# Will this change to a Trainium2 kernel pass its check?

The kernel runs 3 model parts in a row (tinystar, lstm, stablelm) on the 8 cores of one Trainium2 chip. It is written with Tile and Bass and kept as a source tree under src/, which a build step joins into one file. The check builds it, runs it in the instruction-level simulator with the race detector on, and compares the outputs with a reference. The source before the change passes.

## The change

~~~diff
--- a/src/common/norm.py
+++ b/src/common/norm.py
@@ -22,7 +22,7 @@
     nc = k.nc
     for i in range(n):
         s = source(i)
-        if i % 3 == 2:
+        if i % 2:
             nc.scalar.activation(out=out[:, i, :], in_=ps[:, s * P : (s + 1) * P], func=ACT.Identity, scale=gain[:, i : i + 1], bias=bias[:, i : i + 1])
             continue
         k.mark = nc.vector.tensor_scalar(out=out[:, i, :], in0=ps[:, s * P : (s + 1) * P], scalar1=gain[:, i : i + 1], scalar2=bias[:, i : i + 1], op0=ALU.mult, op1=ALU.add)
--- a/src/lstm/config.py
+++ b/src/lstm/config.py
@@ -3,7 +3,7 @@
 K = WIDTH // P
 ROWS = STEPS * SEQS
 SKIP = 256
-PARTS = ((0, 6), (6, 8))
+PARTS = ((0, 7), (7, 8))
 NEXT_ROWS = 128
 SOURCE_K = 6
 I, F, G, O = range(4)
--- a/src/lstm/plan.py
+++ b/src/lstm/plan.py
@@ -2,7 +2,7 @@
 from src.common.arena import Span
 from src.common.kit import BF16, CORES, F32
 from src.tinystar.config import RUN
-from src.lstm.config import GATES, K, NEXT_ROWS, P, PARTS, ROWS, SEQS, SOURCE_K, STEPS, WIDTH
+from src.lstm.config import GATES, K, NEXT_ROWS, P, ROWS, SEQS, SOURCE_K, STEPS, WIDTH
 LOAD, HAND, LAST = "t1.attend", "hand", "l7"
 def spans():
     out = [
@@ -18,11 +18,10 @@
         Span("l_xT2", [P, CORES, 2, SOURCE_K, RUN], BF16, HAND, LAST),
         Span("l_x_own", [P, ROWS], BF16, HAND, LAST),
         Span("l_next", [NEXT_ROWS, P], BF16, "l1", "l2"),
-        Span("l_y1", [SEQS, STEPS, P], BF16, HAND, LAST),
+        Span("l_y1", [SEQS, STEPS, P], BF16, HAND, "end"),
     ]
     used = ["l0", "l2"] + [f"l{min(s, STEPS - 1)}" for s in range(2, STEPS + 1)]
     out += [Span(f"l_state{s}", [P, K, SEQS], BF16, HAND, used[s]) for s in range(STEPS + 1)]
-    out += [Span("l_y1_all", [SEQS, CORES, (PARTS[1][1] - PARTS[1][0]) * P], BF16, "l7", "end")]
     out += [Span(f"l_mine{s}", [P, SEQS], BF16, HAND, LAST) for s in range(2)]
     out += [Span(f"l_cell{s}", [P, SEQS], F32, HAND, LAST) for s in range(2)]
     out += [Span(f"l_act{s}", [P, 8, SEQS], F32, HAND, LAST) for s in range(2)]
--- a/src/lstm/project.py
+++ b/src/lstm/project.py
@@ -11,16 +11,16 @@
     at, count = s * SEQS, min(SEQS, NEXT_ROWS - s * SEQS)
     if count > 0:
         nc.vector.tensor_copy(a.tile("l_next")[at : at + count, :], ps[0:count, :])
-def buffer(k):
-    return k.nc.dram_tensor("y1_first", [CORES, SEQS, (PARTS[0][1] - PARTS[0][0]) * P], BF16)[:, :, :]
+def buffer(k, part):
+    first, last = PARTS[part]
+    return k.nc.dram_tensor(f"y1_all{part}", [CORES, SEQS, (last - first) * P], BF16)[:, :, :]
 def send(k, part):
     first, last = PARTS[part]
     y1 = k.arena.tile("l_y1")[:, first:last, :].rearrange("p s n -> p (s n)")
     return k.exchange.to_first(f"y1{part}", y1)
 def store(k, part, every):
     first, last = PARTS[part]
-    order = "c p" if part == 0 else "p c"
-    view = k.outs[1].rearrange(f"(s p) (c n) -> {order} s n", p=SEQS, n=P)
+    view = k.outs[1].rearrange("(s p) (c n) -> c p s n", p=SEQS, n=P)
     def rows():
         for s in range(first, last):
             k.nc.sync.dma_start(out=view[:, :, s, :], in_=every[:, :, (s - first) * P : (s - first + 1) * P])
--- a/src/schedule.py
+++ b/src/schedule.py
@@ -6,11 +6,11 @@
 from src.lstm import load as l_load, plan as l_plan, project as l_project, start as l_start, step as l_step
 from src.lstm.config import PAIR, PARTS, STEPS
 from src.stablelm import inputs as s_inputs, load as s_load, plan as s_plan, project as s_project, qkv as s_qkv, rope, score, soft, value
-from src.stablelm.config import CHUNKS, HELD, K as K_BLOCKS, LOADS, SCORES, TURNS, VALUES
+from src.stablelm.config import CHUNKS, HELD, K as K_BLOCKS, LOADS, SCORES, TURNS
 from src.tinystar import attend, ffn, finish, load as t_load, plan as t_plan, project as t_project, qkv as t_qkv
 from src.tinystar.config import LAYERS, P, RUN
 STAGES = ["setup"] + [f"t{i}.{s}" for i in range(LAYERS) for s in ("norm", "qkv", "attend", "proj", "ffn")]
-STAGES += ["hand"] + [f"l{s}" for s in range(STEPS)] + ["svalue", "sproj", "end"]
+STAGES += ["hand"] + [f"l{s}" for s in range(STEPS)] + ["end"]
 def all_spans():
     return consts.spans("setup", "end") + warm.spans("setup", "l7") + stream.spans("setup", "t1.ffn") + t_plan.spans() + l_plan.spans() + s_plan.spans()
 WARM_NORM, WARM_EXCHANGE = 12, 12
@@ -54,38 +54,32 @@
 def lstm(k, y0, y0T, between):
     slots = {n: flat(k.arena.tile(f"l_xT{n[1]}"), 2) for n in ("x1", "x2")}
     slots |= {f"state{s}": k.arena.tile(f"l_state{s}")[:] for s in range(1, STEPS + 1)}
-    slots |= {"x3": k.arena.tile("s_x")[:], "y0": finish.buffer(k), "y10": l_project.buffer(k)}
+    slots |= {"x3": k.arena.tile("s_x")[:], "mixT": flat(k.arena.tile("s_mixT_all"), 2)}
+    slots |= {"y0": finish.buffer(k), "y2": s_project.buffer(k)} | {f"y1{n}": l_project.buffer(k, n) for n in range(len(PARTS))}
     with k.exchange.session(slots), by_hand(k, "PE", "DVE", "ACT", "POOL"):
         l_start.inputs(k, y0T)
         twice = l_start.state(k)
         l_start.own_block(k)
-        k.stream.hold(slots["x2"])
-        states = [k.arena.tile("l_state0")[:]]
+        states, banks = [k.arena.tile("l_state0")[:]], l_step.input_parts(k, 0)
         for s in range(STEPS):
-            if s % PAIR == 0:
-                banks = l_step.input_parts(k, s)
-            if s != HELD:
-                between.loads(s, None)
             if s == 2:
                 l_project.step_rows(k, 1, states[2])
                 s_inputs.gather(k)
             l_step.state_part(k, s, banks, states[s])
             mine, twice = l_step.cell(k, s, banks, twice)
             states.append(l_step.spread(k, s, mine))
-            if s == 3:
-                between.y0 = k.exchange.to_first("y0", y0[:])
+            between.sends(s, y0)
+            between.loads(s, slots["x3"] if s == HELD else None)
             if s not in (0, 2):
                 l_project.step_rows(k, s - 1, states[s])
-            if s == HELD:
-                between.loads(s, slots["x3"])
-            between.step(s)
+            between.first(s)
+            if s % PAIR == 1 and s + 1 < STEPS:
+                banks = l_step.input_parts(k, s + 1)
+            between.then(s)
             if s < 2:
                 warm.products(k, WARM_EXCHANGE, 7)
-            if s == 5:
-                finish.store(k, between.y0)
-            if s == PARTS[0][1]:
-                between.y1 = l_project.send(k, 0)
         l_project.step_rows(k, STEPS - 1, states[STEPS])
+        between.last()
 class Between:
     def __init__(self, k):
         self.k, self.raw = k, {}
@@ -104,36 +98,52 @@
     def turns(self, s):
         for chunk in TURNS.get(s, ()):
             self.turn(chunk)
-    def step(self, s):
+    def sends(self, s, y0):
+        if s == 3:
+            self.y0 = self.k.exchange.to_first("y0", y0[:])
+        if s == 5:
+            finish.store(self.k, self.y0)
+        if s == STEPS - 1:
+            self.y1 = l_project.send(self.k, 0)
+    def first(self, s):
         k = self.k
         if s == 2:
             self.hT = s_qkv.normed(k)
         if s == 3:
-            ps = s_qkv.start(k)
-            s_qkv.products(k, ps, self.hT, range(K_BLOCKS))
-            self.qkv = s_qkv.rows(k, ps)
+            self.ps = s_qkv.start(k)
+            s_qkv.products(k, self.ps, self.hT, range(K_BLOCKS))
+        if s == 5:
+            self.scores(s)
+            self.p = soft.softmax(k, score.stored(k, self.ps))
+    def then(self, s):
+        k = self.k
+        if s == 3:
+            self.qkv = s_qkv.rows(k, self.ps)
             rope.turn(k, self.qkv)
-            self.qd = score.columns(k, self.qkv)
+            self.qd, self.ps = score.columns(k, self.qkv), score.start(k)
             score.new_key(k, self.qkv)
-        if s == 4:
-            self.ps = score.start(k)
-        if s in SCORES:
-            for c in range(*SCORES[s]):
-                score.past(k, self.ps, self.qd, c)
+        self.turns(s)
+        if s in (3, 4):
+            self.scores(s)
         if s == 5:
-            self.p = soft.softmax(k, score.stored(k, self.ps))
             self.new_ps = value.new_part(k, self.qkv)
-            self.pd = value.columns(k, self.p)
+            self.pd, self.ps = value.columns(k, self.p), value.start(k)
         if s == 6:
-            self.ps = value.start(k)
-        if s in VALUES:
-            for c in range(*VALUES[s]):
+            for c in range(CHUNKS):
                 value.past(k, self.ps, self.pd, c)
-        self.turns(s)
-def stablelm(k, begun):
-    for c in range(VALUES[STEPS - 1][1], CHUNKS):
-        value.past(k, begun.ps, begun.pd, c)
-    return value.mix(k, begun.ps, begun.new_ps)
+            self.mixT = value.mix(k, self.ps, self.new_ps)
+            s_load.out_weight(k)
+        if s == 7:
+            s_project.output(k, self.mixT)
+    def scores(self, s):
+        for c in range(*SCORES[s]):
+            score.past(self.k, self.ps, self.qd, c)
+    def last(self):
+        k = self.k
+        y1 = l_project.send(k, 1)
+        s_project.store(k)
+        l_project.store(k, 0, self.y1)
+        l_project.store(k, 1, y1)
 def run(tc, ctx, kit):
     k = kit
     k.arena = Arena(tc, ctx, all_spans(), STAGES)
@@ -145,12 +155,4 @@
     s_load.vectors(k)
     score.clear(k)
     lstm(k, y0, y0T, begun)
-    last = {"y11": k.arena.tile("l_y1_all")[:], "y2": k.arena.tile("s_y2_all")[:], "mixT": flat(k.arena.tile("s_mixT_all"), 2)}
-    with k.exchange.session(last):
-        s_load.out_weight(k)
-        l_project.store(k, 0, begun.y1)
-        mixT = stablelm(k, begun)
-        y1 = l_project.send(k, 1)
-        l_project.store(k, 1, y1)
-        s_project.output(k, mixT)
 
--- a/src/stablelm/config.py
+++ b/src/stablelm/config.py
@@ -13,9 +13,8 @@
 CHUNKS = SEQS // CHUNK
 RAWS = 3
 TURN = 4
-LOADS = {2: (0, 1, 2), 3: (3, 4, 5, 6, 7, 8), 4: (9, 10, 11, 12), 5: (13,), 6: (14, 15)}
+LOADS = {2: (0, 1, 2), 3: (3, 4, 5, 6, 7, 8), 4: (9, 10, 11), 5: (12, 13), 6: (14, 15)}
 TURNS = {2: (0, 1), 3: (2, 3, 4), 4: (5, 6, 7)}
 HELD = 2
-SCORES = {4: (0, 4), 5: (4, 8)}
-VALUES = {6: (0, 4), 7: (4, 7)}
+SCORES = {3: (0, 2), 4: (2, 5), 5: (5, 8)}
 
--- a/src/stablelm/plan.py
+++ b/src/stablelm/plan.py
@@ -4,15 +4,14 @@
 from src.stablelm.config import CHUNK, CHUNKS, HALF, HEAD, HI, K, LO, LOADS, OWN, OWN_WIDTH, P, PAST, RAWS, ROT, SCORES, SEQS, TURNS
 PARAM_ROWS = 2 * K
 def spans():
-    z = "end"
     out = norm.spans("s", HALF, "l2", "l2") + params.spans("s", PARAM_ROWS, "hand", "hand", "l2")
     out += [
         Span("s_w_qkv", [P, K, 3 * OWN_WIDTH], BF16, "t0.attend", "l3"),
-        Span("s_w_o", [P, K, OWN_WIDTH], BF16, "l7", z),
+        Span("s_w_o", [P, K, OWN_WIDTH], BF16, "l6", "l7"),
         Span("s_b_qkv", [1, 3 * OWN_WIDTH], BF16, "hand", "l3"),
         Span("s_turn", [P, 2 * ROT], BF16, "hand", "l3"),
-        Span("s_x", [P, CORES, P], BF16, "hand", z),
-        Span("s_x_own", [P, OWN_WIDTH], BF16, "l2", z),
+        Span("s_x", [P, CORES, P], BF16, "hand", "l2"),
+        Span("s_x_own", [P, OWN_WIDTH], BF16, "l2", "l7"),
         Span("s_hT", [P, K, P], BF16, "l2", "l3"),
         Span("s_qkv", [P, 3 * OWN_WIDTH], F32, "l3", "l5"),
         Span("s_rot", [P, 4, 2 * OWN, ROT], F32, "l3", "l3"),
@@ -23,19 +22,18 @@
         Span("s_sT", [P, SEQS * OWN], F32, "l5", "l5"),
         Span("s_p", [P, LO, OWN, HI], BF16, "l5", "l5"),
         Span("s_e", [P, OWN, LO, HI], F32, "l5", "l5"),
-        Span("s_pd", [P, SEQS, LO, OWN], BF16, "hand", "svalue"),
+        Span("s_pd", [P, SEQS, LO, OWN], BF16, "hand", "l6"),
         Span("s_pv", [P, OWN_WIDTH], BF16, "l5", "l5"),
-        Span("s_mixT", [P, 2, P], BF16, "svalue", "svalue"),
-        Span("s_mix_half", [P, 2, P], F32, "svalue", "svalue"),
-        Span("s_odd", [HEAD, SEQS, OWN], F32, "svalue", "svalue"),
-        Span("s_mixT_all", [P, CORES, 2, P], BF16, "l7", z),
-        Span("s_y2", [P, OWN_WIDTH], BF16, "sproj", z),
-        Span("s_y2_all", [P, CORES, OWN_WIDTH], BF16, "l7", z),
+        Span("s_mixT", [P, 2, P], BF16, "l6", "l6"),
+        Span("s_mix_half", [P, 2, P], F32, "l6", "l6"),
+        Span("s_odd", [HEAD, SEQS, OWN], F32, "l6", "l6"),
+        Span("s_mixT_all", [P, CORES, 2, P], BF16, "hand", "l7"),
+        Span("s_y2", [P, OWN_WIDTH], BF16, "l7", "end"),
     ]
     turned = {c: f"l{s}" for s, chunks in TURNS.items() for c in chunks}
     come = {c: f"l{s}" for s, chunks in LOADS.items() for c in chunks}
     out += [Span(f"s_k{i}", [P, CHUNK, LO * HEAD], BF16, turned[i], "l4" if i < SCORES[4][1] else "l5") for i in range(CHUNKS)]
     out += [Span(f"s_raw{i}", [P, CHUNK, LO * HEAD], BF16, come[i], "l4") for i in range(RAWS)]
-    out += [Span(f"s_v{i}", [P, CHUNK, LO * HEAD], BF16, come[CHUNKS + i], "svalue") for i in range(CHUNKS)]
+    out += [Span(f"s_v{i}", [P, CHUNK, LO * HEAD], BF16, come[CHUNKS + i], "l6") for i in range(CHUNKS)]
     return out
 
--- a/src/stablelm/project.py
+++ b/src/stablelm/project.py
@@ -1,5 +1,7 @@
-from src.common.kit import ALU
-from src.stablelm.config import K, OWN_WIDTH, P
+from src.common.kit import ALU, BF16, CORES
+from src.stablelm.config import K, OWN_WIDTH, P, SEQS
+def buffer(k):
+    return k.nc.dram_tensor("y2_all", [CORES, SEQS, OWN_WIDTH], BF16)[:, :, :]
 def output(k, mixT):
     nc, a = k.nc, k.arena
     ps, w = a.bank(4, [P, OWN_WIDTH]), a.tile("s_w_o")
@@ -7,6 +9,8 @@
         nc.tensor.matmul(ps[:], lhsT=mixT[:, i // 2, i % 2, :], rhs=w[:, i, :], start=i == 0, stop=i == K - 1)
     mine = a.tile("s_y2")
     nc.vector.tensor_tensor(out=mine[:], in0=ps[:], in1=a.tile("s_x_own")[:], op=ALU.add)
-    every = k.exchange.to_first("y2", mine[:])
-    k.exchange.on_first(lambda: nc.sync.dma_start(out=k.outs[2], in_=every.rearrange("p c f -> p (c f)")))
+    k.y2 = k.exchange.to_first("y2", mine[:])
+def store(k):
+    view = k.outs[2].rearrange("b (c n) -> c b n", c=CORES)
+    k.exchange.on_first(lambda: k.nc.sync.dma_start(out=view, in_=k.y2))
 
~~~

## Review

The diff moves the lstm, stablelm and output sends of src/schedule.py into one session and drops the last one. What order do the calls of the unchanged file have in lstm, and what do they pass to the exchange?

~~~text
$ cat -n src/schedule.py | sed -n '1,80p'
1	from src.common import consts, stream, warm
2	from src.common.arena import Arena
3	from src.common.exchange import Exchange
4	from src.common.order import by_hand
5	from src.common.stream import Stream
6	from src.lstm import load as l_load, plan as l_plan, project as l_project, start as l_start, step as l_step
7	from src.lstm.config import PAIR, PARTS, STEPS
8	from src.stablelm import inputs as s_inputs, load as s_load, plan as s_plan, project as s_project, qkv as s_qkv, rope, score, soft, value
9	from src.stablelm.config import CHUNKS, HELD, K as K_BLOCKS, LOADS, SCORES, TURNS, VALUES
10	from src.tinystar import attend, ffn, finish, load as t_load, plan as t_plan, project as t_project, qkv as t_qkv
11	from src.tinystar.config import LAYERS, P, RUN
12	STAGES = ["setup"] + [f"t{i}.{s}" for i in range(LAYERS) for s in ("norm", "qkv", "attend", "proj", "ffn")]
13	STAGES += ["hand"] + [f"l{s}" for s in range(STEPS)] + ["svalue", "sproj", "end"]
14	def all_spans():
15	    return consts.spans("setup", "end") + warm.spans("setup", "l7") + stream.spans("setup", "t1.ffn") + t_plan.spans() + l_plan.spans() + s_plan.spans()
16	WARM_NORM, WARM_EXCHANGE = 12, 12
17	def flat(tile, lead):
18	    names = " ".join("abc"[: len(tile.shape) - lead])
19	    return tile[:].rearrange(f"p r {names} -> p r ({names})") if len(tile.shape) > 3 else tile[:]
20	def tinystar(k):
21	    x_in = t_load.tokens(k)
22	    t_load.norms(k)
23	    t_load.weights(k, 0, "kv")
24	    k.stream.hold(x_in[P - RUN :])
25	    t_load.weights(k, 0, "q")
26	    t_load.vectors(k)
27	    with k.exchange.session({f"kv{i}": k.arena.tile(f"t_kv_all{i}")[:] for i in range(LAYERS)}):
28	        for layer in range(LAYERS):
29	            hT = t_qkv.normed(k, layer, 0, 7, x_in if layer == 0 else None)
30	            every = t_qkv.keys_values(k, layer, hT)
31	            if layer == 0:
32	                t_load.mask(k)
33	                t_load.blanks(k)
34	            k.stream.hold(every)
35	            for part in ("o", "up", "down"):
36	                t_load.weights(k, layer, part)
37	            if layer == 0:
38	                s_load.weights(k)
39	                for part in ("kv", "q"):
40	                    t_load.weights(k, 1, part)
41	            else:
42	                l_load.weights(k)
43	            qz, out = t_qkv.queries(k, layer, hT)
44	            warm.products(k, WARM_EXCHANGE, 6, out)
45	            keys, values = t_qkv.spread(k, every)
46	            mixT = attend.attend(k, qz, keys, values)
47	            out = t_project.attention_out(k, layer, mixT)
48	            warm.products(k, WARM_NORM, 4, out)
49	            hT = t_qkv.normed(k, layer, 1, 5)
50	            out = ffn.ffn(k, layer, hT)
51	            if layer + 1 < LAYERS:
52	                warm.products(k, WARM_NORM, 4, out)
53	    return finish.rounded(k)
54	def lstm(k, y0, y0T, between):
55	    slots = {n: flat(k.arena.tile(f"l_xT{n[1]}"), 2) for n in ("x1", "x2")}
56	    slots |= {f"state{s}": k.arena.tile(f"l_state{s}")[:] for s in range(1, STEPS + 1)}
57	    slots |= {"x3": k.arena.tile("s_x")[:], "y0": finish.buffer(k), "y10": l_project.buffer(k)}
58	    with k.exchange.session(slots), by_hand(k, "PE", "DVE", "ACT", "POOL"):
59	        l_start.inputs(k, y0T)
60	        twice = l_start.state(k)
61	        l_start.own_block(k)
62	        k.stream.hold(slots["x2"])
63	        states = [k.arena.tile("l_state0")[:]]
64	        for s in range(STEPS):
65	            if s % PAIR == 0:
66	                banks = l_step.input_parts(k, s)
67	            if s != HELD:
68	                between.loads(s, None)
69	            if s == 2:
70	                l_project.step_rows(k, 1, states[2])
71	                s_inputs.gather(k)
72	            l_step.state_part(k, s, banks, states[s])
73	            mine, twice = l_step.cell(k, s, banks, twice)
74	            states.append(l_step.spread(k, s, mine))
75	            if s == 3:
76	                between.y0 = k.exchange.to_first("y0", y0[:])
77	            if s not in (0, 2):
78	                l_project.step_rows(k, s - 1, states[s])
79	            if s == HELD:
80	                between.loads(s, slots["x3"])
~~~

Those lines show lstm opening a session with the slots x1, x2, state1 onward, x3, y0 and y10; the body of run, with the last session, lies beyond line 80. The diff calls to_first, on_first and session of src/common/exchange.py, imported at line 3. Where in src/ is every exchange entry called or defined?

~~~text
$ grep -rnE 'to_first|on_first|to_all|exchange\.|def session|stream\.hold|def (hold|load|step|wait)|dram_tensor|semaphore' src
src/tinystar/finish.py:15:    return k.nc.dram_tensor("y0_all", [CORES, P, WIDTH], BF16)[:, :, :]
src/tinystar/finish.py:18:    k.exchange.on_first(lambda: k.nc.sync.dma_start(out=view, in_=every.rearrange("c (i j) d -> c i (j d)", i=BLOCKS)))
src/tinystar/qkv.py:21:    return k.exchange.gather(f"kv{layer}", mine[:])
src/schedule.py:24:    k.stream.hold(x_in[P - RUN :])
src/schedule.py:27:    with k.exchange.session({f"kv{i}": k.arena.tile(f"t_kv_all{i}")[:] for i in range(LAYERS)}):
src/schedule.py:34:            k.stream.hold(every)
src/schedule.py:58:    with k.exchange.session(slots), by_hand(k, "PE", "DVE", "ACT", "POOL"):
src/schedule.py:62:        k.stream.hold(slots["x2"])
src/schedule.py:76:                between.y0 = k.exchange.to_first("y0", y0[:])
src/schedule.py:92:    def load(self, chunk):
src/schedule.py:99:    def loads(self, s, arrived):
src/schedule.py:101:            self.k.stream.hold(arrived)
src/schedule.py:107:    def step(self, s):
src/schedule.py:149:    with k.exchange.session(last):
src/common/stream.py:14:        self.sems = [k.tc.alloc_semaphore(f"stream{i}") for i in range(DEPTH)]
src/common/stream.py:15:    def hold(self, arrived):
src/common/stream.py:17:    def load(self, tile, *parts):
src/common/exchange.py:13:    def session(self, slots):
src/common/exchange.py:23:    def to_first(self, name, mine):
src/common/exchange.py:35:    def on_first(self, store):
src/lstm/step.py:45:    return k.exchange.gather(f"state{s + 1}", mine[:])
src/lstm/start.py:6:    k.exchange.gather("x1", y0T[:, 1].rearrange("p k j -> p (k j)"), "R p f -> S p R f")
src/lstm/start.py:7:    k.exchange.gather("x2", y0T[:, 2:4].rearrange("p i k j -> p (i k j)"), "R p f -> S p R f")
src/lstm/project.py:3:def step_rows(k, s, state):
src/lstm/project.py:15:    return k.nc.dram_tensor("y1_first", [CORES, SEQS, (PARTS[0][1] - PARTS[0][0]) * P], BF16)[:, :, :]
src/lstm/project.py:19:    return k.exchange.to_first(f"y1{part}", y1)
src/lstm/project.py:27:    k.exchange.on_first(rows)
src/build.py:158:def load(name):
src/stablelm/inputs.py:5:    every = k.exchange.gather("x3", k.arena.tile("l_next")[:])
src/stablelm/project.py:10:    every = k.exchange.to_first("y2", mine[:])
src/stablelm/project.py:11:    k.exchange.on_first(lambda: nc.sync.dma_start(out=k.outs[2], in_=every.rearrange("p c f -> p (c f)")))
src/stablelm/value.py:40:    return k.exchange.gather("mixT", mine[:].rearrange("p n s -> p (n s)")).rearrange("p c (n s) -> p c n s", n=2)
~~~

The grep listed the entries of src/common/exchange.py at lines 13, 23 and 35, and dram_tensor buffers in src/tinystar/finish.py and src/lstm/project.py. How does the exchange count arrivals, how many semaphores does a session hold, and what does the receiver of to_first wait on?

~~~text
$ cat -n src/common/exchange.py | sed -n '1,70p'
1	from contextlib import contextmanager
2	from concourse.bass import MemoryType
3	from concourse.libnrt import CoreAddress, get_dma_mask_from_physical
4	from concourse.replica_groups import logical_to_physical_core_id
5	from src.common.kit import CORES
6	from src.common.order import ENGINES
7	ARMS = 128
8	GROUPS = [list(range(CORES))]
9	class Exchange:
10	    def __init__(self, k):
11	        self.k, self.cc, self.slots = k, None, {}
12	    @contextmanager
13	    def session(self, slots):
14	        with self.k.tc.collective(replica_groups=GROUPS, shared_outs=list(slots.values()), sems=len(slots)) as cc:
15	            self.cc, self.slots = cc, {n: (ap, sem) for (n, ap), sem in zip(slots.items(), cc.sems)}
16	            yield
17	        self.cc, self.slots = None, {}
18	    def gather(self, name, mine, pattern="R p f -> S p R f"):
19	        out, sem = self.slots[name]
20	        inc = self.cc.remote_dma_broadcast_einops(out, mine, remote_sem=sem, repeat=pattern)
21	        self.cc.wait_inc(sem, inc, acquire=[out])
22	        return out
23	    def to_first(self, name, mine):
24	        out, sem = self.slots[name]
25	        self.k.nc.scalar.dma_start(out=slot(out, 0), in_=mine)
26	        arrived = sum(bin(route(r, r)[1]).count("1") for r in range(1, CORES))
27	        for arm in self.k.tc.SwitchCoreId([ENGINES["POOL"]], n=ARMS):
28	            rank = arm.logical % CORES
29	            if rank:
30	                first, mask = route(arm.logical, rank)
31	                self.cc.remote_dma(slot(out, rank), mine, remote_sem=sem, pid=first.pnc, routing_id=first.rid, dma_engine_mask=mask)
32	            else:
33	                self.cc.wait_inc(sem, arrived, acquire=[out])
34	        return out
35	    def on_first(self, store):
36	        with self.k.tc.issue_after(self.k.stream.last):
37	            for arm in self.k.tc.SwitchCoreId([ENGINES["SP"]], n=ARMS):
38	                if arm.logical % CORES == 0:
39	                    store()
40	def slot(buffer, rank):
41	    return buffer[:, rank] if buffer.space == MemoryType.SB else buffer[rank]
42	def route(logical, rank):
43	    here, there = logical_to_physical_core_id(logical, 0), logical_to_physical_core_id(logical - rank, 0)
44	    return CoreAddress.from_physical(there), get_dma_mask_from_physical(here, there)
~~~

A session gives each slot its own semaphore; to_first copies the own part by a scalar DMA, and on rank 0 calls cc.wait_inc with the counted arrivals and acquire=[out]. The diff calls l_project.send from sends, ahead of step_rows in the loop. Which step's rows does step_rows write into l_y1, on which engine, and does send then read rows not yet written?

~~~text
$ cat -n src/lstm/project.py | sed -n '1,28p'
1	from src.common.kit import BF16, CORES
2	from src.lstm.config import K, NEXT_ROWS, P, PARTS, SEQS
3	def step_rows(k, s, state):
4	    nc, a = k.nc, k.arena
5	    ps = a.bank(3, [SEQS, P])
6	    nc.tensor.matmul(ps[:], lhsT=k.consts.ones[:, :SEQS], rhs=a.tile("l_b_o")[:], start=True, stop=False)
7	    nc.tensor.matmul(ps[:], lhsT=a.tile("l_x_own")[:, s * SEQS : (s + 1) * SEQS], rhs=k.consts.ident[:], start=False, stop=False)
8	    for i in range(K):
9	        nc.tensor.matmul(ps[:], lhsT=state[:, i, :], rhs=a.tile("l_w_o")[:, i, :], start=False, stop=i == K - 1)
10	    nc.vector.tensor_copy(a.tile("l_y1")[:, s, :], ps[:])
11	    at, count = s * SEQS, min(SEQS, NEXT_ROWS - s * SEQS)
12	    if count > 0:
13	        nc.vector.tensor_copy(a.tile("l_next")[at : at + count, :], ps[0:count, :])
14	def buffer(k):
15	    return k.nc.dram_tensor("y1_first", [CORES, SEQS, (PARTS[0][1] - PARTS[0][0]) * P], BF16)[:, :, :]
16	def send(k, part):
17	    first, last = PARTS[part]
18	    y1 = k.arena.tile("l_y1")[:, first:last, :].rearrange("p s n -> p (s n)")
19	    return k.exchange.to_first(f"y1{part}", y1)
20	def store(k, part, every):
21	    first, last = PARTS[part]
22	    order = "c p" if part == 0 else "p c"
23	    view = k.outs[1].rearrange(f"(s p) (c n) -> {order} s n", p=SEQS, n=P)
24	    def rows():
25	        for s in range(first, last):
26	            k.nc.sync.dma_start(out=view[:, :, s, :], in_=every[:, :, (s - first) * P : (s - first + 1) * P])
27	    k.exchange.on_first(rows)
~~~

Line 10 writes l_y1[:, s] and lines 18 and 19 send slices first to last - 1; with PARTS (0, 7), slice 6 is written by step_rows(6), which the new loop calls after sends(7) if STEPS is 8. Hazards: an early slice 6, shared arena bytes, s_x freed inside the session. How does the arena place and release spans?

~~~text
$ cat -n src/common/arena.py | sed -n '1,80p'
1	import random
2	import concourse.bass as bass
3	from concourse import mybir
4	SBUF_LIMIT = 192 * 1024
5	BANK_BYTES = 2048
6	ALIGN = 64
7	WIDTH = {mybir.dt.float32: 4, mybir.dt.int32: 4, mybir.dt.uint32: 4, mybir.dt.bfloat16: 2}
8	def per_partition(shape, dtype):
9	    n = WIDTH[dtype]
10	    for d in shape[1:]:
11	        n *= d
12	    return n
13	class Span:
14	    def __init__(self, name, shape, dtype, first, last, at=None):
15	        self.name, self.shape, self.dtype = name, list(shape), dtype
16	        self.first, self.last, self.at = first, last, at
17	        self.bytes = -(-per_partition(shape, dtype) // ALIGN) * ALIGN
18	def lay(order, live):
19	    done, found = [], {}
20	    for s in order:
21	        a, b = live[s.name]
22	        at = s.at or 0
23	        for lo, hi in sorted((found[o.name], found[o.name] + o.bytes) for o in done if live[o.name][0] <= b and a <= live[o.name][1]):
24	            if at + s.bytes <= lo:
25	                break
26	            assert s.at is None or hi <= at, f"{s.name} is pinned on used bytes"
27	            at = max(at, hi)
28	        found[s.name] = at
29	        done.append(s)
30	    return found, max(found[s.name] + s.bytes for s in order)
31	def place(spans, stages):
32	    index = {s: i for i, s in enumerate(stages)}
33	    live = {s.name: (index[s.first], index[s.last]) for s in spans}
34	    shake, best = random.Random(1), None
35	    for n in range(400):
36	        weight = {s.name: s.bytes * shake.uniform(1 - n / 400, 1) for s in spans}
37	        found, top = lay(sorted(spans, key=lambda s: (s.at is None, -weight[s.name], live[s.name][0])), live)
38	        best = min(best or (top, found), (top, found), key=lambda x: x[0])
39	        if best[0] <= SBUF_LIMIT:
40	            return best[1]
41	    raise AssertionError(f"the plan takes {best[0]} bytes of a partition, {SBUF_LIMIT} are there")
42	class Arena:
43	    def __init__(self, tc, ctx, spans, stages):
44	        assert len({s.name for s in spans}) == len(spans), "two spans share a name"
45	        self.spans = {s.name: s for s in spans}
46	        self.offsets = place(spans, stages)
47	        self.sbuf = ctx.enter_context(tc.tile_pool(name="arena", bufs=1))
48	        self.psum = ctx.enter_context(tc.tile_pool(name="banks", bufs=1, space=bass.MemoryType.PSUM))
49	        self.made, self.count = {}, 0
50	    def tile(self, name):
51	        if name not in self.made:
52	            s = self.spans[name]
53	            self.made[name] = self.sbuf.tile(s.shape, s.dtype, name=name, tag=name, offset=self.offsets[name])
54	        return self.made[name]
55	    def fresh(self, name, shape=None, dtype=None):
56	        s = self.spans[name]
57	        self.count += 1
58	        shape, dtype = shape or s.shape, dtype or s.dtype
59	        assert per_partition(shape, dtype) <= s.bytes, f"{name}: {shape} does not fit"
60	        label = f"{name}_{self.count}"
61	        return self.sbuf.tile(list(shape), dtype, name=label, tag=label, offset=self.offsets[name])
62	    def bank(self, number, shape, dtype=mybir.dt.float32):
63	        self.count += 1
64	        n = per_partition(shape, dtype)
65	        assert number * BANK_BYTES + n <= 8 * BANK_BYTES
66	        label = f"bank{number}_{self.count}"
67	        return self.psum.tile(list(shape), dtype, name=label, tag=label, offset=number * BANK_BYTES)
~~~

The arena places spans by size and by their first and last stage, so the moved stages in src/lstm/plan.py and src/stablelm/plan.py bear on which bytes are shared; it does not itself check reads. Slice 6 stays open until STEPS is known. What are STEPS, PAIR, SEQS and NEXT_ROWS in src/lstm/config.py?

~~~text
$ cat -n src/lstm/config.py | sed -n '1,25p'
1	P = 128
2	STEPS, SEQS, WIDTH, GATES = 8, 96, 1024, 4
3	K = WIDTH // P
4	ROWS = STEPS * SEQS
5	SKIP = 256
6	PARTS = ((0, 6), (6, 8))
7	NEXT_ROWS = 128
8	SOURCE_K = 6
9	I, F, G, O = range(4)
10	BANKS = ((G, I), (F,), (O,))
11	PAIR = 2
~~~

STEPS is 8, so sends(7) sends l_y1[:, 0:7] before step_rows(6) writes slice 6: that hazard fires in program order. Still open is what answers for it. Does lib/concourse reject or flag a read of bytes not yet written, at build or in the simulator?

~~~text
$ grep -rnE '[Uu]ninit|[Uu]nwritten|never written|not written|before (it is |being )?writ|read.before.write|stale' lib/concourse
(library or docs, not printed)
~~~

The slice 6 hazard is firm from src/lstm/project.py line 10 and STEPS of 8. The diff also moves calls that lstm makes under by_hand of src/common/order.py, which names PE, DVE, ACT and POOL. Does src/common/order.py keep program order on these engines?

~~~text
$ grep -rnE 'def |ENGINES|priority|order|yield|with ' src/common/order.py
2:ENGINES = {"PE": mybir.EngineType.PE, "DVE": mybir.EngineType.DVE, "ACT": mybir.EngineType.Activation, "POOL": mybir.EngineType.Pool, "SP": mybir.EngineType.SP}
3:def by_hand(k, *names):
4:    return k.tc.manual_schedule(engines={ENGINES[n] for n in names})
5:def behind(k, later, earlier, why):
~~~

The grep over lib/concourse pointed to check_uninitialized_reads at line 176 of timeline_sim.py, where its default is True; the order.py lines show by_hand puts named engines under a manual schedule. How does the simulator apply that flag?

~~~text
$ grep -rnE 'uninitialized_read|[Uu]ninitiali[sz]ed|require_finite|require_nnan|release.*(poison|nan)|memset_nan|fill_nan|poison' lib/concourse/bass_interp.py
(library or docs, not printed)
~~~

Those lines did not show how the read flag is applied. What do docs/ say of reading SBUF that nothing has written, or that another tile held?

~~~text
$ grep -rnE '[Uu]ninit|[Uu]nwritten|never written|not (yet )?(been )?written|poison|nothing (has )?wr[io]t' docs
(library or docs, not printed)
~~~

The docs hits did not show what holds for SBUF reads. timeline_sim.py line 176 named a flag for unwritten reads. Which lib lines define what that check catches, for a DMA source in SBUF such as l_y1[:, 6]?

~~~text
$ grep -rnE 'uninitialized|uninitialised|last wrote|last_writer|another tensor|different tensor' lib/concourse
(library or docs, not printed)
~~~

bass_interp_rust.pyi lines 453 to 465 showed that by default a read of unwritten bytes, or bytes of another tensor, raises. Open: banks held across steps by the moved calls, and names the diff removed. Which src lines take each bank, touch l_y1, or still name svalue, sproj or VALUES?

~~~text
$ grep -rnE '\.bank\(|svalue|sproj|VALUES|l_y1|s_y2_all|y1_first' src
src/tinystar/mix.py:9:    bank = a.bank(6 + pair % 2, [P, 512])
src/tinystar/project.py:20:    ps = k.arena.bank(0, [P, WIDTH])
src/tinystar/finish.py:8:    ps = a.bank(5, [P, WIDTH], BF16)
src/tinystar/ffn.py:9:    rows = a.bank(6, [P, WIDTH])
src/tinystar/ffn.py:13:        ps = a.bank(c % 4, [P, per, P])
src/tinystar/attend.py:8:        ps = k.arena.bank(3 * (pair % 2) + b, [128, cols])
src/tinystar/qkv.py:7:    ps = a.bank(bank, [P, WIDTH], BF16)
src/tinystar/qkv.py:15:    ps = a.bank(2, [P, P])
src/tinystar/qkv.py:25:    ps = a.bank(0, [P, KW, P])
src/tinystar/qkv.py:44:    ps = a.bank(3, [P, BLOCKS, CHUNKS, HEAD], BF16)
src/schedule.py:9:from src.stablelm.config import CHUNKS, HELD, K as K_BLOCKS, LOADS, SCORES, TURNS, VALUES
src/schedule.py:13:STAGES += ["hand"] + [f"l{s}" for s in range(STEPS)] + ["svalue", "sproj", "end"]
src/schedule.py:129:        if s in VALUES:
src/schedule.py:130:            for c in range(*VALUES[s]):
src/schedule.py:134:    for c in range(VALUES[STEPS - 1][1], CHUNKS):
src/schedule.py:148:    last = {"y11": k.arena.tile("l_y1_all")[:], "y2": k.arena.tile("s_y2_all")[:], "mixT": flat(k.arena.tile("s_mixT_all"), 2)}
src/common/params.py:21:        ps = a.bank(bank, [P, total], BF16)
src/common/warm.py:9:    zeros, ps = k.arena.tile("zeros"), k.arena.bank(bank, [P, COLS])
src/lstm/step.py:7:        ps = a.bank(b, [P, len(gates), PAIR * SEQS])
src/lstm/start.py:25:    ps = a.bank(7, [P, K + 2, SEQS], BF16)
src/lstm/project.py:5:    ps = a.bank(3, [SEQS, P])
src/lstm/project.py:10:    nc.vector.tensor_copy(a.tile("l_y1")[:, s, :], ps[:])
src/lstm/project.py:15:    return k.nc.dram_tensor("y1_first", [CORES, SEQS, (PARTS[0][1] - PARTS[0][0]) * P], BF16)[:, :, :]
src/lstm/project.py:18:    y1 = k.arena.tile("l_y1")[:, first:last, :].rearrange("p s n -> p (s n)")
src/lstm/plan.py:21:        Span("l_y1", [SEQS, STEPS, P], BF16, HAND, LAST),
src/lstm/plan.py:25:    out += [Span("l_y1_all", [SEQS, CORES, (PARTS[1][1] - PARTS[1][0]) * P], BF16, "l7", "end")]
src/stablelm/soft.py:6:    ps, new, e, p = a.bank(4, [P, OWN, PAST]), a.tile("s_new"), a.tile("s_e"), a.tile("s_p")
src/stablelm/config.py:20:VALUES = {6: (0, 4), 7: (4, 7)}
src/stablelm/score.py:15:    ps = a.bank(6, [P, 2, SEQS], BF16)
src/stablelm/score.py:24:    return k.arena.bank(7, [P, SEQS, OWN])
src/stablelm/project.py:5:    ps, w = a.bank(4, [P, OWN_WIDTH]), a.tile("s_w_o")
src/stablelm/plan.py:26:        Span("s_pd", [P, SEQS, LO, OWN], BF16, "hand", "svalue"),
src/stablelm/plan.py:28:        Span("s_mixT", [P, 2, P], BF16, "svalue", "svalue"),
src/stablelm/plan.py:29:        Span("s_mix_half", [P, 2, P], F32, "svalue", "svalue"),
src/stablelm/plan.py:30:        Span("s_odd", [HEAD, SEQS, OWN], F32, "svalue", "svalue"),
src/stablelm/plan.py:32:        Span("s_y2", [P, OWN_WIDTH], BF16, "sproj", z),
src/stablelm/plan.py:33:        Span("s_y2_all", [P, CORES, OWN_WIDTH], BF16, "l7", z),
src/stablelm/plan.py:39:    out += [Span(f"s_v{i}", [P, CHUNK, LO * HEAD], BF16, come[CHUNKS + i], "svalue") for i in range(CHUNKS)]
src/stablelm/value.py:6:    ps, pd = a.bank(7, [P, LO, SEQS], BF16), a.tile("s_pd")
src/stablelm/value.py:19:    ps = a.bank(6, [P, 2, SEQS], BF16)
(43 lines in all)
~~~

The last lines showed step_rows as the one writer of l_y1 (project.py line 10), bank 7 used by score.start and value.py line 6, and no svalue, sproj or VALUES outside hunks of the diff in the 40 of 43 lines printed. They did not show how long each bank is held, so that stays open. Does the check raise on the early slice 6?

## Verdict

1. The change widens PARTS[0] to (0, 7) and sends that part in sends(7), STEPS being 8, and merges the last session into lstm.
2. Before: PARTS[0] was (0, 6) and, per the diff, the send stood at the end of iteration 6, after step_rows(5) had run. Slices 0 to 5 of l_y1 were written by then.
3. Now: in iteration 7 sends(7) precedes step_rows(6, states[7]). project.py line 10 writes l_y1[:, s], the one write of l_y1 that the grep over src/ printed; lines 18 and 19 send slices 0 to 6. Slice 6 is unwritten at that point.
4. exchange.py lines 25 and 31 read that slice in the local and the remote DMA. A Tile wait likely orders the later write behind the send, so a race is unlikely, but nothing gives the send the right data.
5. The risk that weighs most: bass_interp_rust.pyi lines 453 to 465 say that, by default, reading unwritten bytes or another tensor's raises. No step writes the slice earlier, so either kind applies. It likely comes out as a bad read.
6. Open: placement within SBUF_LIMIT, s_x and s_mixT_all bytes in one session, how long banks 4, 6 and 7 are held, and engine order under by_hand. Deadlock or out of memory at build would come first; nothing read points to either. Leftover names appear only in lines the diff changes, among 40 of 43 hits printed.

Forecast: bad read.

## The check

~~~text
tile_stack_tinystar_lstm_stablelm.py: 39 modules, 1236 lines
E   concourse.bass_interp.WorkerFailure: Worker process crashed during simulation: 1 (exit code 1), 2 (exit code 1), 3 (exit code 1), 6 (exit code 1)
E   Worker 1 raised RuntimeError: Attempt to read data for sbuf tensor l_y1_2154 (id: 188) accessed memory that's potentially conflicting with
E     - t_vT_129_1259 (debug: Some(OpDebugInfo(OpDebugInfoData { op_name: None, tensorizer_id: None, filename: Some("tile_stack_tinystar_lstm_stablelm.py"), lineno: Some(80), bass_funcname: Some("common_arena__Arena.fresh"), kernel_name: Some("test_tile_stack_tinystar_lstm_stablelm:timed_kernel"), 
E    [len(self.mem_ids) = 250]
E   caused by RuntimeError: in instruction I-3615: OpDebugInfo(OpDebugInfoData { op_name: None, tensorizer_id: None, filename: Some("tile_stack_tinystar_lstm_stablelm.py"), lineno: Some(121), bass_funcname: Some("common_exchange__Exchange.to_first"), kernel_name: Some("test_tile_stack_tinystar_lstm_stablelm:timed_kernel"), 
E   (The other workers' errors are in this exception's `raised`, and on stderr.)
1 failed
~~~

## Finding the cause

The check raised a bad read: I-3615, issued from to_first, read l_y1 where t_vT_129_1259 was the last writer. step_rows fills slice 6 only after sends(7). Which exact lines of the changed loop, sends and first can carry the send behind step_rows(6), and what else runs between the two at s == 7?

~~~text
$ cat -n src/schedule.py | sed -n '54,133p'
54	def lstm(k, y0, y0T, between):
55	    slots = {n: flat(k.arena.tile(f"l_xT{n[1]}"), 2) for n in ("x1", "x2")}
56	    slots |= {f"state{s}": k.arena.tile(f"l_state{s}")[:] for s in range(1, STEPS + 1)}
57	    slots |= {"x3": k.arena.tile("s_x")[:], "mixT": flat(k.arena.tile("s_mixT_all"), 2)}
58	    slots |= {"y0": finish.buffer(k), "y2": s_project.buffer(k)} | {f"y1{n}": l_project.buffer(k, n) for n in range(len(PARTS))}
59	    with k.exchange.session(slots), by_hand(k, "PE", "DVE", "ACT", "POOL"):
60	        l_start.inputs(k, y0T)
61	        twice = l_start.state(k)
62	        l_start.own_block(k)
63	        states, banks = [k.arena.tile("l_state0")[:]], l_step.input_parts(k, 0)
64	        for s in range(STEPS):
65	            if s == 2:
66	                l_project.step_rows(k, 1, states[2])
67	                s_inputs.gather(k)
68	            l_step.state_part(k, s, banks, states[s])
69	            mine, twice = l_step.cell(k, s, banks, twice)
70	            states.append(l_step.spread(k, s, mine))
71	            between.sends(s, y0)
72	            between.loads(s, slots["x3"] if s == HELD else None)
73	            if s not in (0, 2):
74	                l_project.step_rows(k, s - 1, states[s])
75	            between.first(s)
76	            if s % PAIR == 1 and s + 1 < STEPS:
77	                banks = l_step.input_parts(k, s + 1)
78	            between.then(s)
79	            if s < 2:
80	                warm.products(k, WARM_EXCHANGE, 7)
81	        l_project.step_rows(k, STEPS - 1, states[STEPS])
82	        between.last()
83	class Between:
84	    def __init__(self, k):
85	        self.k, self.raw = k, {}
86	    def load(self, chunk):
87	        if chunk < CHUNKS:
88	            self.raw[chunk] = s_load.keys(self.k, chunk)
89	        else:
90	            s_load.values(self.k, chunk - CHUNKS)
91	    def turn(self, chunk):
92	        s_load.turn(self.k, chunk, self.raw.pop(chunk))
93	    def loads(self, s, arrived):
94	        if arrived is not None:
95	            self.k.stream.hold(arrived)
96	        for chunk in LOADS.get(s, ()):
97	            self.load(chunk)
98	    def turns(self, s):
99	        for chunk in TURNS.get(s, ()):
100	            self.turn(chunk)
101	    def sends(self, s, y0):
102	        if s == 3:
103	            self.y0 = self.k.exchange.to_first("y0", y0[:])
104	        if s == 5:
105	            finish.store(self.k, self.y0)
106	        if s == STEPS - 1:
107	            self.y1 = l_project.send(self.k, 0)
108	    def first(self, s):
109	        k = self.k
110	        if s == 2:
111	            self.hT = s_qkv.normed(k)
112	        if s == 3:
113	            self.ps = s_qkv.start(k)
114	            s_qkv.products(k, self.ps, self.hT, range(K_BLOCKS))
115	        if s == 5:
116	            self.scores(s)
117	            self.p = soft.softmax(k, score.stored(k, self.ps))
118	    def then(self, s):
119	        k = self.k
120	        if s == 3:
121	            self.qkv = s_qkv.rows(k, self.ps)
122	            rope.turn(k, self.qkv)
123	            self.qd, self.ps = score.columns(k, self.qkv), score.start(k)
124	            score.new_key(k, self.qkv)
125	        self.turns(s)
126	        if s in (3, 4):
127	            self.scores(s)
128	        if s == 5:
129	            self.new_ps = value.new_part(k, self.qkv)
130	            self.pd, self.ps = value.columns(k, self.p), value.start(k)
131	        if s == 6:
132	            for c in range(CHUNKS):
133	                value.past(k, self.ps, self.pd, c)
~~~

The lines show sends(7) at line 71, step_rows(6) at line 74 and first(7) at line 75; at s == 7 first has no branch. Loads read at 72 have no chunk for 7 in LOADS of the diff. Does the send at the head of first, right behind step_rows(6), let the check pass?

The message names l_y1 read by the to_first of I-3615, with bytes that t_vT_129_1259 wrote last. With PARTS[0] widened to (0, 7), part 0 reads l_y1 slices 0 to 6 (src/lstm/project.py). Slice 6 is written by step_rows(6), which the loop in src/schedule.py calls at line 74 in iteration s == 7. The change placed the send of part 0 in sends(7), called at line 71, three lines ahead of that write. In program order the send therefore reads slice 6 before its first write, and finds the bytes an earlier arena tile left there. The lines of the change that set it off are PARTS and the branch s == STEPS - 1 of sends (lines 106 and 107).

~~~diff
--- a/src/schedule.py
+++ b/src/schedule.py
@@ -103,10 +103,10 @@
             self.y0 = self.k.exchange.to_first("y0", y0[:])
         if s == 5:
             finish.store(self.k, self.y0)
-        if s == STEPS - 1:
-            self.y1 = l_project.send(self.k, 0)
     def first(self, s):
         k = self.k
+        if s == STEPS - 1:
+            self.y1 = l_project.send(k, 0)
         if s == 2:
             self.hT = s_qkv.normed(k)
         if s == 3:
~~~

The bad read of l_y1 should go away, since step_rows(6) precedes the send in program order and first runs directly behind it. The check likely passes; a further fault in the single session or in the bank use was not ruled out by the lines read.

~~~text
tile_stack_tinystar_lstm_stablelm.py: 39 modules, 1236 lines
Relative error of output 0 in the simulator: 4.514e-03
Relative error of output 1 in the simulator: 4.790e-03
Relative error of output 2 in the simulator: 5.901e-03
1 passed
~~~

The fix was run again with one part left out at a time (lines of the changed kernel):
- src/schedule.py:106: needed; without it: E   concourse.bass_interp.WorkerFailure: Worker process crashed during simulation: 1 (exit code 1), 2 (exit code 1), 4 (exit code 1), 8 (exit code 1)
- src/schedule.py:110: needed; without it: E   AttributeError: 'schedule__Between' object has no attribute 'y1'. Did you mean: 'y0'?

## Why

The change widened PARTS[0] in src/lstm/config.py to (0, 7), so l_project.send(k, 0) reads slices 0 to 6 of l_y1. In src/schedule.py, iteration s == 7 called between.sends(7) before step_rows(6), whose tensor_copy in src/lstm/project.py writes slice 6. The to_first instruction I-3615 therefore read l_y1 bytes "potentially conflicting with" t_vT_129_1259. Moving only that send into first(7), directly behind step_rows(6), made the check pass with PARTS still (0, 7); with the early send left in, workers crashed again, though that printed line names no tensor.

To carry away: in the source before the change and in the version that passed, each part of l_y1 was sent after the step_rows call for its last slice, and in the version that failed part 0 was sent before it.

Read before the verdict: src/schedule.py:1-80, src/common/exchange.py:1-70, src/lstm/project.py:1-28, src/common/arena.py:1-80, src/lstm/config.py:1-25.
